# Will this change to a Trainium2 kernel pass its check?

The kernel runs 3 model parts in a row (tinystar, lstm, stablelm) on the 8 cores of one Trainium2 chip. It is written with Tile and Bass and kept as a source tree under src/, which a build step joins into one file. The check builds it, runs it in the instruction-level simulator with the race detector on, and compares the outputs with a reference. The source before the change passes.

## The change

~~~diff
--- a/src/common/stream.py
+++ b/src/common/stream.py
@@ -1,5 +1,6 @@
 RING = 10
 RUN, LONG = 512, 1536
+PAUSE = 600
 def split(out, in_, n):
     return [(out[:, i:i + n], in_[:, i:i + n]) for i in range(0, out.shape[1], n)]
 class Load:
@@ -33,6 +34,9 @@
         self.loads, self.sent = [], 0
     def add(self, loads):
         self.loads += loads
+    def behind(self, s, lane, n):
+        s.sp.wait(lane, n)
+        self.lanes.nc.sync.nop(cycle_cnt=PAUSE)
     def pump(self, s, n=1):
         for load in self.loads[self.sent:self.sent + n]:
             lane = self.rings[self.sent % RING]
--- a/src/duet.py
+++ b/src/duet.py
@@ -90,22 +90,22 @@
         low, high, y0, y1 = (0, 1), (2, 3), list(self.outputs.y0.values()), self.outputs.y1
         return (
             (self.second_drive, self.pump(3), self.drive(1, low), self.warm(2), self.turn(6)),
-            (self.drive(1, high), self.own_inputs, self.pump(2), self.drive(2, low), self.own_rows(0), self.first_rows(0), self.warm(4, 7), self.decode.prepare,
+            (self.drive(1, high), self.own_inputs, self.pump(3), self.drive(2, low), self.own_rows(0), self.first_rows(0), self.warm(4, 7), self.decode.prepare,
              self.turn(6)),
             (self.pump(2), self.drive(2, high), self.drive(3, low + high), self.fold(2)),
-            (self.pump(2), self.turned, self.qkv(0), self.qkv(1), self.own_rows(2), self.stored(*y0[:2])),
-            (self.own_columns, self.pump(4), self.rotate, self.own_rows(3), self.queries, self.scores(0), self.rows(0), self.scores(1)),
-            (self.pump(3), self.scores(2), self.qkv(2), self.rows(1), self.weigh(0), self.scores(3), self.weigh(1), self.rows(2), self.spread(0),
-             self.stored(*y0[2:4])),
-            (self.pump(1), self.mixed(0), self.rows(3), self.spread(1), self.weigh(2), self.mixed(1), self.weigh(3), self.spread(2), self.own_rows(4)),
-            (self.taken(0), self.finished(0), self.mixed(2), self.spread(3), self.own_rows(5), self.mixed(3), self.stored(*y0[4:], *y1[:2])),
+            (self.pump(3), self.turned, self.qkv(0), self.qkv(1), self.stored(*y0[:2])),
+            (self.own_columns, self.pump(3), self.rotate, self.qkv(2), self.queries, self.scores(0), self.rows(0)),
+            (self.pump(3), self.scores(1), self.own_rows(2), self.weigh(0), self.scores(2), self.rows(1), self.spread(0), self.weigh(1), self.stored(*y0[2:4])),
+            (self.pump(2), self.scores(3), self.rows(2), self.mixed(0), self.rows(3), self.weigh(2), self.spread(1), self.own_rows(3)),
+            (self.mixed(1), self.taken(0), self.finished(0), self.weigh(3), self.spread(2), self.mixed(2), self.spread(3), self.mixed(3), self.own_rows(4, 5),
+             self.stored(*y0[4:], y1[0])),
         )
     def sends(self):
         ls, sl, out = self.ls, self.sl, self.outputs
         first = lambda n, *rows: [lambda: self.exchange.to_first(*(out.rows(ls, i) for i in rows), kept=[out.tokens(ls, n)])]
         store = lambda *ns: [lambda: out.store_tokens(*ns)]
-        behind = (first(0), first(1), [], first(2) + store(0, 1), first(3, 0), first(4) + store(2, 3), first(5, 1),
-                  store(4, 5) + [lambda i=i: out.store_rows(i) for i in range(2)])
+        behind = (first(0), first(1), [], first(2) + store(0, 1), first(3, 0), first(4) + store(2, 3), first(5),
+                  store(4, 5) + [lambda: out.store_rows(0)])
         return [([lambda: self.exchange.gather(sl.x[:], ls.first[:])] if n == 2 else [], b) for n, b in enumerate(behind)]
     def run(self, outputs):
         self.outputs = outputs
@@ -115,7 +115,7 @@
             start.start_state(s, arena, c, ls)
             c.table(s, Act.Exp)
         for n, (pieces, sends) in enumerate(zip(self.pieces(), self.sends())):
-            steps.run(lanes, arena, c, ls, n, self.exchange, pieces, sends, ahead.get(n, {}))
+            steps.run(lanes, arena, c, ls, n, self.stream, self.exchange, pieces, sends, ahead.get(n, {}))
             if n == 2:
                 with Section(lanes, "statistics") as s:
                     heads.statistics(s, sl)
@@ -130,11 +130,11 @@
             self.exchange.gather(sl.mixall[half][:].rearrange("p r u b -> p r (u b)"), sl.mixt[half][:].rearrange("p u b -> p (u b)"))
         output.run(lanes, arena, sl, 0)
         output.run(lanes, arena, sl, 1)
-        rows = [outputs.rows(ls, i) for i in (2, 3)]
+        rows = [outputs.rows(ls, i) for i in (1, 2, 3)]
         last = [(sl.y2all[half][part], sl.y2[half][part], lambda r, half=half, part=part: sl.y2all[half][part, r, :], range(8))
                 for half, part in enumerate((slice(0, 64), slice(64, 128)))]
-        self.exchange.to_first(rows[0], last[0], rows[1], last[1], settle=ls.y0[:])
-        for i in (2, 3):
+        self.exchange.to_first(*rows[:2], last[0], rows[2], last[1], settle=ls.y0[:])
+        for i in (1, 2, 3):
             outputs.store_rows(i)
         for half in range(2):
             outputs.store_last(sl.y2all[half], half)
--- a/src/lstm/steps.py
+++ b/src/lstm/steps.py
@@ -1,6 +1,6 @@
 from src.common.order import Section
 from src.lstm import cell
-def run(lanes, arena, c, p, n, exchange, pieces, sends, ahead):
+def run(lanes, arena, c, p, n, stream, exchange, pieces, sends, ahead):
     i, t = divmod(n, 2)
     with Section(lanes, f"step{n}") as s:
         s.early(s.pe, arena.pairs[cell.PAIR[i]])
@@ -21,8 +21,7 @@
         s.give(p.w_back.name, s.pe)
         s.done(s.pe, p.w_back, state, arena.pairs[cell.PAIR[i]])
         s.stated = s.dve.n
-        s.sp.wait(s.dve, s.stated)
-        lanes.nc.sync.nop(cycle_cnt=600)
+        stream.behind(s, s.dve, s.stated)
         for piece in pieces:
             piece(s)
     for send in sends[0]:
--- a/src/schedule.py
+++ b/src/schedule.py
@@ -24,15 +24,15 @@
     slots = ts.slots.tensors
     for i, load in enumerate(values[12:]):
         load.over(sl.keys[i])
-    for i, slot in ((0, 5), (2, 2), (4, 3), (6, 4)):
+    for i, slot in ((0, 1), (2, 2), (4, 3), (6, 4)):
         for load in values[i:i + 2]:
             load.over(slots[slot])
     w_back, w_in, h0a, h0b, c0, b_in, b_out, w_own = lstm_load.loads(ins, c, ls)
-    for slot, loads in ((0, w_q), (1, w_k), (6, (c0, *w_v))):
+    for slot, loads in ((0, w_q), (5, w_k), (6, (c0, *w_v))):
         for load in loads:
             load.over(slots[slot])
-    return [*first, *second[:3], w_back, w_in, h0a, h0b, b_in, b_out, w_own, *second[3:], c0, *values[:2], *keys[:12], *w_q, *keys[12:15], *w_v, *w_k,
-            keys[15], *values[2:12], *w_o, *values[12:]]
+    return [*first, *second[:3], w_back, w_in, h0a, h0b, b_in, b_out, w_own, *second[3:], c0, *w_k, *keys[:12], *w_q, *keys[12:15], *w_v,
+            keys[15], *values[:12], w_o[0], *values[12:], w_o[1]]
 def run(tc, ins, outs):
     nc = tc.nc
     arena, lanes = Arena(nc), Lanes(tc, DMAS)
--- a/src/stablelm/plan.py
+++ b/src/stablelm/plan.py
@@ -2,7 +2,7 @@
 from src.common.norm import STATS
 from src.stablelm.config import BATCH, CHUNK, GROUPS, HALF, HEADS, KT, OWN, PER, ROT, RUN
 KB = 1024
-VALUES = (("ring", 45 * KB), ("ring", 18 * KB), ("ring", 27 * KB), ("ring", 36 * KB), ("raw", 0), ("ring", 0), ("keys", 0), ("keys", 8 * KB))
+VALUES = (("ring", 9 * KB), ("ring", 18 * KB), ("ring", 27 * KB), ("ring", 36 * KB), ("raw", 0), ("ring", 0), ("keys", 0), ("keys", 8 * KB))
 class Plan:
     def __init__(self, arena):
         const = arena.region("const", skip=14 * KB + 512)
@@ -16,8 +16,8 @@
         self.stack = const.take("sl_stack", [P, OWN // HEADS], BF16)
         self.place = const.take("sl_place", [P, PER], F32)
         self.quarter = const.take("sl_quarter", [P, GROUPS], F32)
-        self.w = [arena.region("ring", skip=skip * KB).take(f"sl_w{n}", [P, KT, OWN], BF16) for n, skip in (("q", 0), ("k", 9), ("v", 54))]
-        self.w_o = arena.region("ring", skip=9 * KB).take("sl_w_o", [P, KT, OWN], BF16)
+        self.w = [arena.region("ring", skip=skip * KB).take(f"sl_w{n}", [P, KT, OWN], BF16) for n, skip in (("q", 0), ("k", 45), ("v", 54))]
+        self.w_o = arena.region("ring", skip=45 * KB).take("sl_w_o", [P, KT, OWN], BF16)
         keys = arena.region("keys")
         self.keys = [keys.take(f"sl_k{i}", [P, CHUNK, P, 2], BF16) for i in range(BATCH // CHUNK)]
         keys = arena.region("keys", skip=P)
--- a/src/tinystar/layers.py
+++ b/src/tinystar/layers.py
@@ -1,16 +1,16 @@
 from src.tinystar import attend, ffn, project, start
 from src.tinystar.config import LAYERS
 def run(lanes, arena, c, p, stream, exchange, ins, vectors, y, beside):
-    gap = start.run(lanes, arena, c, p, stream, ins, *vectors, beside.vectors)
+    gap = start.run(lanes, arena, c, p, stream, ins, *vectors)
     for l in range(LAYERS):
         project.run(lanes, arena, c, p, l, stream, ((5, 0), (2, 3))[l])
         exchange.gather(p.kvall[l][:], p.kv[:])
         if l == 0:
-            start.later(lanes, arena, c, p, gap)
+            start.later(lanes, arena, c, p, gap, beside.vectors)
         attend.run(lanes, arena, c, p, l, stream, (10, 12)[l])
         if l == 0:
             start.second_vectors(lanes, arena, c, p, beside.columns)
             ffn.run(lanes, arena, c, p, l, stream, exchange, (1, 1, 0), lambda s: attend.clear(s, p))
         else:
-            ffn.run(lanes, arena, c, p, l, stream, exchange, (2, 5, 2), beside.hidden, y, beside.wait, beside.hand_over)
+            ffn.run(lanes, arena, c, p, l, stream, exchange, (2, 5, 0), beside.hidden, y, beside.wait, beside.hand_over)
 
--- a/src/tinystar/project.py
+++ b/src/tinystar/project.py
@@ -68,7 +68,7 @@
         tiles = normed(s, arena, c, p, l, G_A, B_A, x, columns)
         s.done(s.dve, p.mv, p.xn, x)
         keys_values(s, arena, p, l, tiles)
-        s.sp.wait(s.dve, s.dve.n)
+        stream.behind(s, s.dve, s.dve.n)
         stream.pump(s, loads[0])
         s.done(s.pe, p.xn, c.ident)
         w = p.slots.take()
--- a/src/tinystar/start.py
+++ b/src/tinystar/start.py
@@ -26,7 +26,7 @@
     s.done(s.dve, gap, p.mask, c.core)
     s.done(s.act, p.maskt, arena.pairs[3])
     s.done(s.pe, arena.pairs[3])
-def run(lanes, arena, c, p, stream, ins, vectors, others, more):
+def run(lanes, arena, c, p, stream, ins, vectors, others):
     nc = lanes.nc
     gap = arena.region("act", skip=36 * 1024).take("gap", [P, 2 * P], F32)
     gaps(nc, gap)
@@ -46,11 +46,11 @@
         load.other_vectors(s, ins, p, 0, others)
         load.first_vectors(s, ins, p, 1, others)
         load.other_vectors(s, ins, p, 1, others)
-        more(s)
     return gap
-def later(lanes, arena, c, p, gap):
+def later(lanes, arena, c, p, gap, more):
     with Section(lanes, "masks") as s:
         masks(s, arena, c, p, gap)
+        more(s)
         s.done(s.pe, p.mask, c.ident)
 def second_vectors(lanes, arena, c, p, more):
     with Section(lanes, "vectors") as s:
~~~

## Review

The change reorders the loads, moves the ring places of w_k, w_o and two value tiles, and moves pieces between LSTM steps. How does src/schedule.py build the load list, and which slots do the loads go over?

~~~text
$ cat -n src/schedule.py | sed -n '1,80p'
1	from src.common.arena import Arena
2	from src.common.consts import Consts
3	from src.common.exchange import Exchange
4	from src.common.order import Lanes
5	from src.common.stream import RING, Stream, split
6	from src.duet import Duet, Early
7	from src.outputs import Outputs
8	from src.lstm import load as lstm_load
9	from src.lstm.config import STEPS
10	from src.lstm.plan import Plan as LstmPlan
11	from src.stablelm import load as stablelm_load
12	from src.stablelm.keys import Keys
13	from src.stablelm.plan import Plan as StablelmPlan
14	from src.tinystar import layers as tinystar
15	from src.tinystar import load as tinystar_load
16	from src.tinystar.plan import Plan as TinystarPlan
17	SENDS = 2 + 2 * 2 + 2 + STEPS + 6 + 1 + STEPS // 2 + 2 + 2 + 1
18	DMAS = RING + 5
19	def all_loads(ins, c, ts, ls, sl):
20	    first, second = tinystar_load.loads(ins, ts, 0), tinystar_load.loads(ins, ts, 1)
21	    keys = stablelm_load.cache(sl.raw, ins["stablelm_k_past"], lambda out, src: split(out, src, 4))
22	    values = stablelm_load.cache(sl.values, ins["stablelm_v_past"], lambda out, src: split(out, src, 4))
23	    w_q, w_k, w_v, w_o = stablelm_load.weights(ins, sl)
24	    slots = ts.slots.tensors
25	    for i, load in enumerate(values[12:]):
26	        load.over(sl.keys[i])
27	    for i, slot in ((0, 5), (2, 2), (4, 3), (6, 4)):
28	        for load in values[i:i + 2]:
29	            load.over(slots[slot])
30	    w_back, w_in, h0a, h0b, c0, b_in, b_out, w_own = lstm_load.loads(ins, c, ls)
31	    for slot, loads in ((0, w_q), (1, w_k), (6, (c0, *w_v))):
32	        for load in loads:
33	            load.over(slots[slot])
34	    return [*first, *second[:3], w_back, w_in, h0a, h0b, b_in, b_out, w_own, *second[3:], c0, *values[:2], *keys[:12], *w_q, *keys[12:15], *w_v, *w_k,
35	            keys[15], *values[2:12], *w_o, *values[12:]]
36	def run(tc, ins, outs):
37	    nc = tc.nc
38	    arena, lanes = Arena(nc), Lanes(tc, DMAS)
39	    ts, ls, sl = TinystarPlan(arena), LstmPlan(arena), StablelmPlan(arena)
40	    stream = Stream(lanes)
41	    def first(s, c):
42	        tinystar_load.first(s, ins, c, ts, lanes.dma())
43	    c = Consts(lanes, arena, first, (*ts.rows, ls.b_out, sl.bias))
44	    outputs = Outputs(nc, outs, c.pid)
45	    stream.add(all_loads(ins, c, ts, ls, sl))
46	    keys, vectors = Keys(sl), [lanes.dma() for _ in range(2)]
47	    buffers = [*(t[:] for t in (*ts.kvall, *ts.htx, ts.partx, *ls.xt, *ls.state, sl.x, *sl.mixall, *sl.y2all)), *outputs.buffers()]
48	    with Exchange(tc, SENDS, buffers) as exchange:
49	        tinystar.run(lanes, arena, c, ts, stream, exchange, ins, vectors, ls.y0, Early(lanes, arena, c, ls, sl, keys, ins, vectors[1]))
50	        Duet(lanes, arena, c, ls, sl, keys, stream, exchange).run(outputs)
~~~

The list order and the slots taken over are now known: values[0:2] go over slot 5 and w_k over slot 1 before the change. How does src/duet.py define the pieces and pumps?

~~~text
$ cat -n src/duet.py | sed -n '1,80p'
1	from src.common import norm
2	from src.common.order import Section
3	from src.common.types import Act
4	from src.common.warm import warm
5	from src.lstm import cell, project, start, steps
6	from src.lstm.config import FORGET, IN
7	from src.stablelm import attend, heads, load, output
8	class Early:
9	    def __init__(self, lanes, arena, c, ls, sl, keys, ins, vectors):
10	        self.arena, self.c, self.ls, self.sl, self.keys, self.ins, self.lane = arena, c, ls, sl, keys, ins, vectors
11	    def vectors(self, s):
12	        load.small(s, self.ins, self.sl, self.lane)
13	    def columns(self, s):
14	        load.columns(s, self.arena, self.c, self.sl, 4)
15	    def hidden(self, s):
16	        self.keys.turn(s, 20)
17	    def wait(self, s):
18	        heads.shift(s, self.arena, self.c, self.sl, 0, 4)
19	        heads.fold(s, self.sl, 0)
20	    def hand_over(self, s, ready):
21	        start.turned(s, self.arena, self.c, self.ls, ready)
22	class Duet:
23	    def __init__(self, lanes, arena, c, ls, sl, keys, stream, exchange):
24	        self.lanes, self.arena, self.c, self.ls, self.sl, self.stream, self.exchange = lanes, arena, c, ls, sl, stream, exchange
25	        self.keys, self.decode, self.own = keys, attend.Decode(lanes.nc, arena, c, sl), lanes.dma()
26	    def turn(self, n):
27	        return lambda s: self.keys.turn(s, n)
28	    def pump(self, n, behind=False):
29	        def piece(s):
30	            if behind:
31	                s.sp.wait(s.dve, s.dve.n)
32	            self.stream.pump(s, n)
33	        return piece
34	    def drive(self, i, quarters, step=(0, 1)):
35	        return lambda s: cell.drive(s, self.arena, self.ls, i, quarters, step)
36	    def second_drive(self, s):
37	        self.drive(0, range(4), (1,))(s)
38	    def shift(self, s):
39	        for n in (1, 2):
40	            heads.shift(s, self.arena, self.c, self.sl, n, 3 + n)
41	    def fold(self, n):
42	        return lambda s: heads.fold(s, self.sl, n)
43	    def warm(self, n, bank=5):
44	        def piece(s):
45	            warm(s, self.arena, bank, self.c.ident[:], self.ls.w_back[:, 0, :], n)
46	            s.done(s.pe, self.c.ident)
47	        return piece
48	    def stored(self, *tensors):
49	        return lambda s: s.hold(s.dve, s.stated, *tensors)
50	    def own_inputs(self, s):
51	        project.own_columns(s, self.c, self.ls, s.dve)
52	    def own_rows(self, *steps):
53	        def piece(s):
54	            for n in steps:
55	                project.rows(s, self.arena, self.c, self.ls, n, 7, s.act)
56	        return piece
57	    def first_rows(self, n):
58	        return lambda s: project.first_rows(s, self.arena, self.ls, n, 6)
59	    def own_columns(self, s):
60	        load.own_input(s, self.c, self.sl, self.own)
61	    def qkv(self, part):
62	        return lambda s: heads.project(s, self.arena, self.c, self.sl, part)
63	    def rotate(self, s):
64	        heads.rotate(s, self.sl)
65	    def queries(self, s):
66	        heads.spread(s, self.arena, self.c, self.sl, self.decode)
67	    def scores(self, g):
68	        return lambda s: self.decode.scores(s, g)
69	    def rows(self, *groups):
70	        return lambda s: self.decode.rows(s, *groups)
71	    def weigh(self, g):
72	        return lambda s: self.decode.weigh(s, g)
73	    def spread(self, g):
74	        return lambda s: self.decode.spread(s, g)
75	    def mixed(self, g):
76	        return lambda s: self.decode.mix(s, g)
77	    def taken(self, half):
78	        def piece(s):
79	            self.decode.take(s, 2 * half)
80	            self.decode.take(s, 2 * half + 1)
~~~

What do the lower lines of src/duet.py set for the steps, the attention tail and the output?

~~~text
$ cat -n src/duet.py | sed -n '81,145p'
81	            self.decode.new_weights(s, half)
82	        return piece
83	    def finished(self, half):
84	        return lambda s: self.decode.finish(s, half)
85	    def ahead(self):
86	        return {0: {FORGET: (self.shift, self.fold(1))}, 2: {FORGET: (self.own_rows(1),), IN: (self.first_rows(1),)}}
87	    def turned(self, s):
88	        heads.turned(s, self.arena, self.c, self.sl)
89	    def pieces(self):
90	        low, high, y0, y1 = (0, 1), (2, 3), list(self.outputs.y0.values()), self.outputs.y1
91	        return (
92	            (self.second_drive, self.pump(3), self.drive(1, low), self.warm(2), self.turn(6)),
93	            (self.drive(1, high), self.own_inputs, self.pump(2), self.drive(2, low), self.own_rows(0), self.first_rows(0), self.warm(4, 7), self.decode.prepare,
94	             self.turn(6)),
95	            (self.pump(2), self.drive(2, high), self.drive(3, low + high), self.fold(2)),
96	            (self.pump(2), self.turned, self.qkv(0), self.qkv(1), self.own_rows(2), self.stored(*y0[:2])),
97	            (self.own_columns, self.pump(4), self.rotate, self.own_rows(3), self.queries, self.scores(0), self.rows(0), self.scores(1)),
98	            (self.pump(3), self.scores(2), self.qkv(2), self.rows(1), self.weigh(0), self.scores(3), self.weigh(1), self.rows(2), self.spread(0),
99	             self.stored(*y0[2:4])),
100	            (self.pump(1), self.mixed(0), self.rows(3), self.spread(1), self.weigh(2), self.mixed(1), self.weigh(3), self.spread(2), self.own_rows(4)),
101	            (self.taken(0), self.finished(0), self.mixed(2), self.spread(3), self.own_rows(5), self.mixed(3), self.stored(*y0[4:], *y1[:2])),
102	        )
103	    def sends(self):
104	        ls, sl, out = self.ls, self.sl, self.outputs
105	        first = lambda n, *rows: [lambda: self.exchange.to_first(*(out.rows(ls, i) for i in rows), kept=[out.tokens(ls, n)])]
106	        store = lambda *ns: [lambda: out.store_tokens(*ns)]
107	        behind = (first(0), first(1), [], first(2) + store(0, 1), first(3, 0), first(4) + store(2, 3), first(5, 1),
108	                  store(4, 5) + [lambda i=i: out.store_rows(i) for i in range(2)])
109	        return [([lambda: self.exchange.gather(sl.x[:], ls.first[:])] if n == 2 else [], b) for n, b in enumerate(behind)]
110	    def run(self, outputs):
111	        self.outputs = outputs
112	        lanes, arena, c, ls, sl, ahead = self.lanes, self.arena, self.c, self.ls, self.sl, self.ahead()
113	        start.send_inputs(ls, self.exchange)
114	        with Section(lanes, "start_state") as s:
115	            start.start_state(s, arena, c, ls)
116	            c.table(s, Act.Exp)
117	        for n, (pieces, sends) in enumerate(zip(self.pieces(), self.sends())):
118	            steps.run(lanes, arena, c, ls, n, self.exchange, pieces, sends, ahead.get(n, {}))
119	            if n == 2:
120	                with Section(lanes, "statistics") as s:
121	                    heads.statistics(s, sl)
122	                norm.power(lanes, c, sl, self.exchange.cc.last_trigger)
123	                with Section(lanes, "centre") as s:
124	                    heads.centre(s, sl)
125	        with Section(lanes, "mix") as s:
126	            self.taken(1)(s)
127	            self.finished(1)(s)
128	            self.own_rows(6, 7)(s)
129	        for half in range(2):
130	            self.exchange.gather(sl.mixall[half][:].rearrange("p r u b -> p r (u b)"), sl.mixt[half][:].rearrange("p u b -> p (u b)"))
131	        output.run(lanes, arena, sl, 0)
132	        output.run(lanes, arena, sl, 1)
133	        rows = [outputs.rows(ls, i) for i in (2, 3)]
134	        last = [(sl.y2all[half][part], sl.y2[half][part], lambda r, half=half, part=part: sl.y2all[half][part, r, :], range(8))
135	                for half, part in enumerate((slice(0, 64), slice(64, 128)))]
136	        self.exchange.to_first(rows[0], last[0], rows[1], last[1], settle=ls.y0[:])
137	        for i in (2, 3):
138	            outputs.store_rows(i)
139	        for half in range(2):
140	            outputs.store_last(sl.y2all[half], half)
~~~

The lines showed pumps of 2, 4, 3 and 1 in steps 3 to 6 becoming 3, 3, 3 and 2, a step-1 pump of 3, own_rows and qkv moved, and row 1 sent in the final exchange. Where does src/stablelm/plan.py place w_q, w_k, w_v, w_o, the keys and the value tiles, and how large is each?

~~~text
$ cat -n src/stablelm/plan.py | sed -n '1,80p'
1	from src.common.types import BF16, F32, P
2	from src.common.norm import STATS
3	from src.stablelm.config import BATCH, CHUNK, GROUPS, HALF, HEADS, KT, OWN, PER, ROT, RUN
4	KB = 1024
5	VALUES = (("ring", 45 * KB), ("ring", 18 * KB), ("ring", 27 * KB), ("ring", 36 * KB), ("raw", 0), ("ring", 0), ("keys", 0), ("keys", 8 * KB))
6	class Plan:
7	    def __init__(self, arena):
8	        const = arena.region("const", skip=14 * KB + 512)
9	        self.rows = const.take("sl_rows", [2 * KT, P], BF16)
10	        self.gain = const.take("sl_gain", [P, KT], F32)
11	        self.shift = const.take("sl_shift", [P, KT], BF16)
12	        self.shifted = const.take("sl_shifted", [P, 6], F32)
13	        self.bias = const.take("sl_bias", [P, 3 * OWN], BF16)
14	        self.cs16 = const.take("sl_cs16", [P, 4, ROT], BF16)
15	        self.cs = const.take("sl_cs", [P, 4, ROT], F32)
16	        self.stack = const.take("sl_stack", [P, OWN // HEADS], BF16)
17	        self.place = const.take("sl_place", [P, PER], F32)
18	        self.quarter = const.take("sl_quarter", [P, GROUPS], F32)
19	        self.w = [arena.region("ring", skip=skip * KB).take(f"sl_w{n}", [P, KT, OWN], BF16) for n, skip in (("q", 0), ("k", 9), ("v", 54))]
20	        self.w_o = arena.region("ring", skip=9 * KB).take("sl_w_o", [P, KT, OWN], BF16)
21	        keys = arena.region("keys")
22	        self.keys = [keys.take(f"sl_k{i}", [P, CHUNK, P, 2], BF16) for i in range(BATCH // CHUNK)]
23	        keys = arena.region("keys", skip=P)
24	        self.raw = [keys.take(f"sl_raw{i}", [P, CHUNK, RUN], BF16) for i in range(BATCH // CHUNK)]
25	        places = [(name, skip + at) for name, skip in VALUES for at in (0, 4 * KB)]
26	        self.values = [arena.region(name, skip=skip).take(f"sl_v{i}", [P, CHUNK, RUN], BF16) for i, (name, skip) in enumerate(places)]
27	        early = arena.region("act")
28	        self.x = early.take("sl_x", [P, 8, P // 2 + STATS], F32)
29	        self.xown = early.take("sl_xown", [P, OWN], BF16)
30	        self.mv = early.take("sl_mv", [P, 2], F32)
31	        self.rstd = early.take("sl_rstd", [P, 1], F32)
32	        self.stat = early.take("sl_stat", [P, 8, GROUPS], F32)
33	        self.ht = arena.region("act", skip=26112).take("sl_ht", [P, KT // 2, P], BF16)
34	        early = arena.region("act", skip=26112 + 4 * KB)
35	        self.qkv = early.take("sl_qkv", [P, 3 * OWN], F32)
36	        self.rot = early.take("sl_rot", [P, 2, 8 * 2 * ROT], F32)
37	        self.qd = early.take("sl_qd", [P, OWN], BF16)
38	        self.qx = early.take("sl_qx", [P, 2, HEADS, BATCH], BF16)
39	        assert early.at <= arena.region("act", skip=36 * KB).at
40	        late = arena.region("act", skip=8 * KB)
41	        self.y2all = [late.take(f"sl_y2all{i}", [P, 8, OWN], BF16) for i in range(2)]
42	        self.xn = arena.region("act", skip=43904).take("sl_xn", [P, HALF], BF16)
43	        dead = arena.region("const", skip=2 * KB)
44	        self.scores = dead.take("sl_scores", [P, GROUPS, P], F32)
45	        self.back = dead.take("sl_back", [P, GROUPS, P], BF16)
46	        self.weights = dead.take("sl_weights", [P, GROUPS, P], BF16)
47	        self.px = [dead.take(f"sl_px{g}", [P, 2, 8, PER], BF16) for g in range(GROUPS)]
48	        self.conv = dead.take("sl_conv", [P, 2, P], F32)
49	        assert dead.at <= arena.region("const", skip=11 * KB).at
50	        late = arena.region("act", skip=16 * KB)
51	        self.m1 = late.take("sl_m1", [P, HEADS, P], BF16)
52	        self.mix32 = late.take("sl_mix32", [P, OWN], F32)
53	        self.mixb = late.take("sl_mixb", [P, OWN], BF16)
54	        self.mixt = [late.take(f"sl_mixt{i}", [P, 2, P // 2], BF16) for i in range(2)]
55	        self.y2 = [late.take(f"sl_y2{i}", [P, OWN], BF16) for i in range(2)]
56	        late = arena.region("act", skip=3 * KB)
57	        self.mixall = [late.take(f"sl_mixall{i}", [P, 8, 2, P // 2], BF16) for i in range(2)]
~~~

How are regions and successive tiles over the same bytes defined in src/common/arena.py?

~~~text
$ cat -n src/common/arena.py | sed -n '1,70p'
1	from src.common.types import BF16, F32, P, U8
2	KB = 1024
3	SIZES = {F32: 4, BF16: 2, U8: 1}
4	REGIONS = {
5	    "const": (0, 17 * KB),
6	    "act": (17 * KB, 47616),
7	    "ring": (17 * KB + 47616, 63 * KB),
8	    "raw": (80 * KB + 47616, 16 * KB),
9	    "keys": (96 * KB + 47616, 64 * KB + 128),
10	}
11	END = 160 * KB + 47616 + 128
12	class Region:
13	    def __init__(self, arena, name, start, size):
14	        self.arena, self.name, self.at, self.end = arena, name, start, start + size
15	    def take(self, name, shape, dtype):
16	        size = SIZES[dtype]
17	        for n in shape[1:]:
18	            size *= n
19	        at = self.at
20	        self.at += -(-size // 32) * 32
21	        assert self.at <= self.end, f"{name} ends {self.at - self.end} bytes behind region {self.name}"
22	        return self.arena.place(name, shape, dtype, at)
23	class Arena:
24	    def __init__(self, nc):
25	        self.nc = nc
26	        self.base = -(-nc.sbuf_base // 32) * 32
27	        self.slab = nc.alloc_sbuf_tensor("arena", [P, END + 32], U8)
28	        self.pairs = [nc.alloc_psum_tensor(f"banks{2 * i}{2 * i + 1}", [P, 1024], F32) for i in range(4)]
29	    def place(self, name, shape, dtype, at):
30	        return self.nc.alloc_sbuf_tensor_at(name, list(shape), dtype, offset=self.base + at)
31	    def region(self, name, skip=0):
32	        start, size = REGIONS[name]
33	        return Region(self, name, start + skip, size - skip)
34	    def bank(self, i, n=1):
35	        first = i % 2 * 512
36	        return self.pairs[i // 2][:, first:first + 512 * n]
37	    def bank16(self, i, n=1):
38	        return self.bank(i, n).bitcast(BF16)
~~~

What do rows and first_rows in src/lstm/project.py read and write?

~~~text
$ cat -n src/lstm/project.py | sed -n '1,60p'
1	import concourse.bass as bass
2	from src.common import moves
3	from src.common.norm import beside, features
4	from src.common.types import P
5	from src.lstm.config import AHEAD, FT, KT, PER, SEQS
6	FIRST = (slice(0, SEQS), slice(SEQS, P))
7	def own_columns(s, c, p, lane):
8	    copy = s.lanes.nc.scalar.copy if lane is s.act else s.lanes.nc.vector.tensor_copy
9	    for i, n in enumerate(AHEAD):
10	        src = p.xt[i][:].rearrange("p r (n f b) -> p n f r b", f=FT, b=PER)[:, :, bass.ds(c.pid % FT, 1)]
11	        out = p.xown[:, i:i + n, :].rearrange("p n (f r b) -> p n f r b", f=1, r=8)
12	        lane.mark(copy(out, src))
13	    lane.mark(copy(p.natural[:].rearrange("p (b r) -> p r b", r=8), c.ident[0:SEQS, 0:SEQS].rearrange("p (r b) -> p r b", r=8)))
14	    s.give(p.xown.name, lane)
15	    s.hand(lane, p.xown, p.natural)
16	    s.done(lane, c.ident, *p.xt)
17	def rows(s, arena, c, p, n, bank, lane):
18	    nc, i, t = s.lanes.nc, *divmod(n, 2)
19	    ps = arena.bank(bank)[0:SEQS, 0:P]
20	    s.claim(s.pe, bank, p.xown.name)
21	    for k in range(KT):
22	        nc.tensor.matmul(ps, lhsT=p.state[n][:, k, :], rhs=p.w_own[:, k, :], start=k == 0, stop=False)
23	    nc.tensor.matmul(ps, lhsT=p.xown[:, n, :], rhs=c.ident[:], start=False, stop=False)
24	    k = s.pe.mark(nc.tensor.matmul(ps, lhsT=c.ones[:, 0:SEQS], rhs=p.b_out[:], start=False, stop=True))
25	    s.done(s.pe, p.w_own, p.state[n], p.xown, p.b_out, c.ident, c.ones, arena.pairs[bank // 2])
26	    k = moves.copy_after(s, lane, p.y1[i][:, t, :], ps, (s.pe, k))
27	    s.give(bank, lane, k)
28	    s.give(("rows", n), lane, k)
29	    s.hand(lane, p.y1[i])
30	    s.done(lane, arena.pairs[bank // 2])
31	def first_rows(s, arena, p, n, bank):
32	    nc, part = s.lanes.nc, FIRST[n]
33	    ps = arena.bank(bank)[part, 0:P]
34	    s.claim(s.pe, bank, ("rows", n))
35	    n = s.pe.mark(nc.tensor.matmul(ps, lhsT=p.natural[:, 0:part.stop - part.start], rhs=p.y1[0][:, n, :], start=True, stop=True))
36	    out = p.first[part, :]
37	    s.give(bank, s.dve, moves.copy_after(s, s.dve, features(out), ps, (s.pe, n)))
38	    s.dve.wait_self()
39	    s.dve.mark(nc.vector.bn_stats(beside(out), features(out)))
40	    s.hand(s.pe, p.y1[0])
41	    s.done(s.pe, p.natural, arena.pairs[bank // 2])
42	    s.hand(s.dve, p.first)
43	    s.done(s.dve, arena.pairs[bank // 2])
~~~

Where does src/lstm/plan.py place the LSTM tiles, and do they share the ring, raw or keys regions?

~~~text
$ cat -n src/lstm/plan.py | sed -n '1,60p'
1	from src.common.types import BF16, F32, P
2	from src.common.norm import STATS
3	from src.lstm.config import AHEAD, FT, HID, KT, PER, SEQS, STEPS
4	class Plan:
5	    def inputs(self, n, k):
6	        src = self.xt[0] if n == 0 else self.xt[1]
7	        return src[:].rearrange("p r (n f b) -> p n f r b", f=FT, b=PER)[:, max(n - 1, 0), k]
8	    def __init__(self, arena):
9	        early = arena.region("act", skip=3072)
10	        self.xt = [early.take(f"ls_xt{i}", [P, 8, n * FT * PER], BF16) for i, n in enumerate(AHEAD)]
11	        act = arena.region("act", skip=12 * 1024)
12	        self.state = [act.take(f"ls_state{i}", [P, KT, SEQS], BF16) for i in range(STEPS)]
13	        h0t = act.at
14	        self.h0t = act.take("ls_h0t", [P, KT, SEQS], BF16)
15	        self.xown = arena.place("ls_xown", [P, STEPS, SEQS], BF16, h0t)
16	        act = arena.region("act", skip=36 * 1024)
17	        self.send = [act.take(f"ls_send{i}", [P, SEQS], BF16) for i in range(2)]
18	        self.cell = [act.take(f"ls_cell{i}", [P, SEQS], F32) for i in range(2)]
19	        self.gate = act.take("ls_gate", [P, 4, SEQS], F32)
20	        self.prod = act.take("ls_prod", [P, 2, SEQS], F32)
21	        self.xsend = act.take("ls_xsend", [P, STEPS, FT, PER], BF16)
22	        self.y1 = [act.take(f"ls_y1{i}", [SEQS, 2, P], BF16) for i in range(4)]
23	        self.y0 = arena.region("act", skip=46080).take("y0", [P, FT * P], BF16)
24	        const = arena.region("const", skip=11 * 1024)
25	        self.w_own = const.take("ls_w_own", [P, KT, P], BF16)
26	        self.b_out = const.take("ls_b_out", [P, P], BF16)
27	        self.b_in = const.take("ls_b_in", [4, P], BF16)
28	        self.b_gate = const.take("ls_b_gate", [P, 4], F32)
29	        self.natural = const.take("ls_natural", [SEQS, SEQS], BF16)
30	        raw = arena.region("raw")
31	        self.w_in = raw.take("ls_w_in", [P, KT, 4 * P], BF16)
32	        self.w_back = raw.take("ls_w_back", [P, KT, 4 * P], BF16)
33	        keys = arena.region("keys", skip=60 * 1024 + P)
34	        self.h0 = [keys.take(f"ls_h0{i}", [SEQS, HID // 2], BF16) for i in range(2)]
35	        late = arena.region("ring", skip=62 * 1024)
36	        self.c0 = late.take("ls_c0", [SEQS, P], BF16)
37	        self.first = late.take("ls_first", [P, P // 2 + STATS], F32)
~~~

Which banks and weights do project, rotate, turned and centre use in src/stablelm/heads.py?

~~~text
$ cat -n src/stablelm/heads.py | sed -n '1,80p'
1	from src.common import moves, norm
2	from src.common.types import Act, P, Alu, Axis
3	from src.stablelm.config import BATCH, E, EPS, GROUPS, HEADS, KT, OWN, PER, ROT
4	TURNED = (range(0, 5), range(5, 8))
5	def statistics(s, p):
6	    norm.finish_stats(s, p, EPS, p.x, norm.beside(p.x[:]))
7	def centre(s, p):
8	    out, x = p.xn[:].rearrange("p (r n) -> p r n", n=P), norm.features(p.x[:])
9	    ready = [norm.centre(s, out[:, 4 * h:4 * h + 4], x[:, 4 * h:4 * h + 4], p) for h in range(2)]
10	    s.done(s.dve, p.mv, p.rstd, p.xn, p.x)
11	    return max(ready)
12	def turned(s, arena, c, p):
13	    for h, lane in enumerate((s.dve, s.act)):
14	        tiles = TURNED[h]
15	        s.claim(s.pe, 6 + h)
16	        n = moves.turn(s, c, arena.bank16(6 + h), [p.xn[:, k * P:(k + 1) * P] for k in tiles])
17	        out = p.ht[:, tiles[0]:tiles[-1] + 1, :].rearrange("p k b -> p (k b)")
18	        moves.copy_after(s, lane, out, arena.bank16(6 + h)[:, 0:len(tiles) * P], (s.pe, n))
19	        s.give(6 + h, lane)
20	        s.give(("ht", h), lane)
21	        s.done(lane, p.ht, arena.pairs[3])
22	    s.done(s.pe, p.xn, c.ident, arena.pairs[3])
23	def shift(s, arena, c, p, n, bank):
24	    nc, w = s.lanes.nc, p.w[n]
25	    ps = arena.bank(bank)[:, 0:2]
26	    s.claim(s.pe, bank)
27	    s.arrived(s.pe, w)
28	    for h in range(2):
29	        for k in range(KT):
30	            last = nc.tensor.matmul(ps[:, h:h + 1], lhsT=w[:, k, h * P:(h + 1) * P], rhs=p.shift[:, k:k + 1], start=k + h == 0, stop=k + h == KT,
31	                                    skip_group_check=True)
32	    s.give(w.name, s.pe, s.pe.mark(last))
33	    s.dve.wait(s.pe, s.pe.n)
34	    col = p.shifted[:, 2 * n:2 * n + 2]
35	    s.give(bank, s.dve, moves.copy(s, s.dve, col, ps))
36	    s.dve.wait_self()
37	    for h in range(2):
38	        out = p.bias[:, n * OWN + h * P:n * OWN + (h + 1) * P]
39	        s.dve.mark(nc.vector.scalar_tensor_tensor(out, c.ident[:], col[:, h:h + 1], out, Alu.mult, Alu.add))
40	    s.done(s.pe, w, p.shift, arena.pairs[bank // 2])
41	    s.done(s.dve, p.bias, p.shifted, c.ident, arena.pairs[bank // 2])
42	def fold(s, p, n):
43	    nc, w = s.lanes.nc, p.w[n]
44	    s.claim(s.act, w.name)
45	    for k in range(KT // 2):
46	        s.dve.wait(s.act, s.act.mark(nc.scalar.activation(w[:, k, :], w[:, k, :], Act.Identity, scale=p.gain[:, k:k + 1])))
47	        high = p.gain[:, KT // 2 + k:KT // 2 + k + 1]
48	        s.dve.mark(nc.vector.scalar_tensor_tensor(w[:, k, :], w[:, KT // 2 + k, :], high, w[:, k, :], Alu.mult, Alu.add))
49	    for lane in (s.act, s.dve):
50	        s.done(lane, w, p.gain)
51	def project(s, arena, c, p, n):
52	    nc = s.lanes.nc
53	    bank, cols = 6 + n % 2, slice(n * OWN, (n + 1) * OWN)
54	    s.claim(s.pe, bank)
55	    ps = arena.bank(bank)[:, 0:OWN]
56	    for h in range(2):
57	        s.claim(s.pe, ("ht", h))
58	        for k in TURNED[h]:
59	            nc.tensor.matmul(ps, lhsT=p.ht[:, k, :], rhs=p.w[n][:, k, :], start=k == 0, stop=False)
60	    k = s.pe.mark(nc.tensor.matmul(ps, lhsT=c.ones[:, 0:P], rhs=p.bias[:, cols], start=False, stop=True))
61	    s.give(p.w[n].name, s.pe, k)
62	    lane = s.dve if n % 2 else s.act
63	    s.give(bank, lane, moves.copy_after(s, lane, p.qkv[:, cols], ps, (s.pe, k)))
64	    s.give("qkv", lane)
65	    s.hand(s.pe, p.ht)
66	    s.done(s.pe, p.w[n], p.bias, c.ones, arena.pairs[3])
67	    s.done(lane, p.qkv, arena.pairs[3])
68	def rotate(s, p):
69	    nc = s.lanes.nc
70	    x = p.qkv[:, 0:2 * OWN].rearrange("p (h t r) -> p h t r", h=2 * HEADS, r=ROT)[:, :, 0:2, :]
71	    a, b = (p.rot[:, i, :].rearrange("p (h t r) -> p h t r", t=2, r=ROT) for i in range(2))
72	    s.claim(s.dve, "qkv")
73	    s.dve.wait_self()
74	    s.dve.mark(nc.vector.tensor_tensor(a, x, p.cs[:, 0:2, :].unsqueeze(1).to_broadcast([P, 2 * HEADS, 2, ROT]), Alu.mult))
75	    for t in range(2):
76	        one = p.cs[:, 2 + t:3 + t, :].to_broadcast([P, 2 * HEADS, ROT])
77	        s.dve.mark(nc.vector.tensor_tensor(b[:, :, t, :], x[:, :, 1 - t, :], one, Alu.mult))
78	    s.dve.wait_self()
79	    n = s.dve.mark(nc.vector.tensor_tensor(x, a, b, Alu.add))
80	    s.dve.wait_self()
~~~

What do mix, take, new_weights and finish in src/stablelm/attend.py need from earlier pieces, and what banks do they use?

~~~text
$ cat -n src/stablelm/attend.py | sed -n '80,159p'
80	        s.act.wait(s.dve, s.dve.n)
81	        for h in range(HEADS):
82	            rows = slice(h * PER, (h + 1) * PER)
83	            moves.copy(s, s.dve if h < 2 else s.act, out[rows, h], src[rows])
84	        for lane in (s.act, s.dve):
85	            self.note(s, lane, "spread", g)
86	            s.done(lane, p.stat, p.weights, p.back, p.px[g])
87	    def mix(self, s, g):
88	        nc, p, bank = self.nc, self.p, MIX[g]
89	        s.claim(s.pe, bank)
90	        self.follow(s, s.pe, "spread", g)
91	        ps = self.arena.bank(bank)[:, 0:8 * PER]
92	        for b in range(g * PER, (g + 1) * PER):
93	            values, at = p.values[b // CHUNK], b % PER * 8
94	            s.arrived(s.pe, values)
95	            for pair in range(2):
96	                last = nc.tensor.matmul(ps[:, at:at + 8], lhsT=values[:, b % CHUNK, pair * P:(pair + 1) * P], rhs=p.px[g][:, pair, :, b % PER],
97	                                        start=at == 0 and pair == 0, stop=b % PER == PER - 1 and pair == 1, skip_group_check=True)
98	        s.pe.mark(last)
99	        self.note(s, s.pe, "mixed", g)
100	        s.done(s.pe, p.px[g], self.arena.pairs[bank // 2], *p.values[PARTS * g:PARTS * (g + 1)])
101	    def take(self, s, g):
102	        p, pair = self.p, self.arena.pairs[MIX[g] // 2]
103	        src = self.arena.bank(MIX[g])[:, 0:8 * PER].rearrange("p (b h s) -> p s h b", h=HEADS, s=2)
104	        for t, lane in enumerate((s.act, s.dve)):
105	            rows = slice(t * E, (t + 1) * E)
106	            self.follow(s, lane, "mixed", g)
107	            moves.copy(s, lane, p.m1[rows, :, g * PER:(g + 1) * PER], src[rows, t])
108	            self.note(s, lane, "taken", g)
109	            s.give(MIX[g], lane)
110	            s.done(lane, p.m1, pair)
111	    def new_weights(self, s, half):
112	        rows = slice(half * 64, half * 64 + 64)
113	        for g in (2 * half, 2 * half + 1):
114	            self.follow(s, s.dve, "spread", g)
115	        s.dve.wait_self()
116	        s.claim(s.pe, 6)
117	        s.give(6, s.dve, regroup(s, self.p, self.arena.bank(6), self.p.stat[:, 5, :], self.p.stat[:, 6, :], half, rows))
118	    def finish(self, s, half):
119	        nc, p = self.nc, self.p
120	        rows = slice(half * 64, half * 64 + 64)
121	        for g in (2 * half, 2 * half + 1):
122	            self.follow(s, s.pe, "taken", g)
123	        s.claim(s.pe, 2 + half)
124	        ps = self.arena.bank(2 + half)[rows, 0:OWN]
125	        for h in range(HEADS):
126	            last = nc.tensor.matmul(ps[:, h * E:(h + 1) * E], lhsT=p.m1[:, h, rows], rhs=p.stack[:], start=h == 0, stop=h == 3, skip_group_check=True)
127	        n = s.pe.mark(last)
128	        s.done(s.pe, self.arena.pairs[1])
129	        heads = lambda t: t.rearrange("p (h e) -> p h e", e=E)
130	        new = heads(p.qkv[rows, 2 * OWN:])
131	        s.claim(s.dve, "qkv")
132	        s.dve.wait_self()
133	        s.dve.mark(nc.vector.tensor_tensor(heads(p.mix32[rows, :]), new, p.stat[rows, 6, :].unsqueeze(2).to_broadcast([64, HEADS, E]), Alu.mult))
134	        s.dve.wait_self()
135	        s.dve.wait(s.pe, n)
136	        n = s.dve.mark(nc.vector.tensor_tensor(p.mixb[rows, :], p.mix32[rows, :], ps, Alu.add))
137	        s.done(s.dve, self.arena.pairs[1])
138	        s.claim(s.pe, 7)
139	        s.pe.wait(s.dve, n)
140	        out = self.arena.bank16(7)[:, 0:P]
141	        n = moves.turn(s, self.c, out, [p.mixb[rows, u * P:(u + 1) * P] for u in range(2)], rows)
142	        s.give(7, s.dve, moves.copy_after(s, s.dve, p.mixt[half][:].rearrange("p u b -> p (u b)"), out, (s.pe, n)))
143	        s.done(s.pe, p.m1, p.stack, p.mixb, self.c.ident, self.arena.pairs[3])
144	        s.alone(self.c, s.dve, p.mixt[half])
145	        s.done(s.dve, p.mix32, p.mixb, p.stat, p.qkv, self.arena.pairs[3])
~~~

The plans put sl_m1 at act 16 KB, with sl_mix32 and sl_mixb after it, while ls_state begins at act 12 KB, and after the change w_o shares slot 5 with w_k. What are the sizes SEQS and KT that fix these extents?

~~~text
$ grep -rnE '^[A-Z][A-Z_0-9, ]* = ' src
src/main.py:2:EIGHT = ("core_a", "core_b", "hbm")
src/outputs.py:4:TOKENS = ((0, 1), (2, 3), (4,), (5,), (6,), (7,))
src/tinystar/config.py:1:LAYERS = 2
src/tinystar/config.py:2:TOKENS, D, HEADS, E, FFN = 1024, 768, 12, 64, 3072
src/tinystar/config.py:3:KT = D // 128
src/tinystar/config.py:4:UT = FFN // 2 // 128
src/tinystar/config.py:5:BLOCKS = UT // KT
src/tinystar/config.py:6:EPS = 1e-5
src/tinystar/config.py:7:SCALE = 0.125
src/tinystar/config.py:8:NEG = -1e30
src/tinystar/config.py:9:JT = 8
src/tinystar/config.py:10:PARTS = (slice(0, 512), slice(512, D))
src/tinystar/config.py:11:GROUPS, PER = 3, 4
src/tinystar/config.py:12:ROWS = 32
src/tinystar/config.py:13:G_A, B_A, G_M, B_M, B_UP, B_Q, B_KV = 0, 6, 12, 18, 24, 36, 48
src/tinystar/config.py:14:VECTORS = 49
src/tinystar/project.py:7:Q_BANKS = (4, 5, 1, 2, 3, 6)
src/tinystar/ffn.py:7:UP_BANKS = (4, 5, 0, 1, 4, 5)
src/tinystar/attend.py:6:FIRST = {3: 0, 2: 6, 1: 2, 0: 2}
src/tinystar/attend.py:7:LATER = {3: 0, 1: 2, 2: 0, 0: 2}
src/tinystar/attend.py:8:UNITS = ((6, 7), (4, 5), (3,), (2,), (1,), (0,))
src/schedule.py:17:SENDS = 2 + 2 * 2 + 2 + STEPS + 6 + 1 + STEPS // 2 + 2 + 2 + 1
src/schedule.py:18:DMAS = RING + 5
src/common/norm.py:4:STATS = 6
src/common/arena.py:2:KB = 1024
src/common/arena.py:3:SIZES = {F32: 4, BF16: 2, U8: 1}
src/common/arena.py:4:REGIONS = {
src/common/arena.py:11:END = 160 * KB + 47616 + 128
src/common/stream.py:1:RING = 10
src/common/stream.py:2:RUN, LONG = 512, 1536
src/common/exchange.py:4:NODE = 128
src/common/types.py:2:F32, BF16, U8 = mybir.dt.float32, mybir.dt.bfloat16, mybir.dt.uint8
src/common/types.py:4:CORES = 8
src/common/types.py:5:P = 128
src/common/types.py:6:GROUPS = [list(range(CORES))]
src/lstm/config.py:1:STEPS, SEQS, HID = 8, 96, 1024
src/lstm/config.py:2:KT = HID // 128
src/lstm/config.py:3:FT = 6
src/lstm/config.py:4:FIRST_I, PER = 32, 12
src/lstm/config.py:5:IN, FORGET, CELL, OUT = range(4)
(65 lines in all)
~~~

SEQS is 96 and lstm KT is 8, so ls_state4 lies at act 12288+4*8*96*2=18432, just where sl_mixb begins at 16384+1024+1024 if OWN is 256; new step 7 runs finished(0) before own_rows(4, 5). What are the exact values of OWN, HEADS, E, BATCH and KT in the stablelm configuration?

~~~text
$ grep -rnE = src/stablelm/config.py
1:BATCH, D, HEADS, E, PAST = 128, 2048, 4, 64, 128
2:HALF = D // 2
3:KT = D // 128
4:OWN = HEADS * E
5:RUN = 4 * E
6:GROUPS, PER = 4, 32
7:CHUNK = 8
8:PARTS = PER // CHUNK
9:ROT = 8
10:EPS = 1e-6
11:SCALE = 0.125
~~~

HEADS is 4 and OWN is 256, so sl_m1 takes 1024 bytes, sl_mix32 1024 and sl_mixb begins at 18432, the first byte of ls_state4; its reader own_rows(4) now comes later. Does any interpreter or detector file in lib/concourse name a read through a name whose bytes were last written through another?

~~~text
$ grep -rnE '([Uu]ninitiali[sz]ed (read|memory|SBUF|byte)|read of (un|memory)|[Ii]nvalid read|reads? .*(another|other|different) (tensor|name|alloc)|UNINIT|wrong tensor|tensor that wrote|mismatched.*tensor)' lib/concourse
(library or docs, not printed)
~~~

bass_interp_rust.pyi line 462 says the simulator by default raises when bytes are unwritten or another tensor's. The tinystar pump sites and slot cursors were not worked through and stay open. Does the check report the read of ls_state4 behind finished(0)?

## Verdict

1. The change moves own_rows(4) from step 6 to step 7, behind taken(0) and finished(0).
2. lstm/plan.py: ls_state begins at act 12288; one state takes 8*96*2=1536 bytes, so ls_state4 is at 12288+4*1536=18432 to 19968. stablelm/plan.py: from 16384 come sl_m1 (4*128*2=1024) and sl_mix32 (256*4=1024), so sl_mixb is at 18432 to 18944 and sl_mixt0 at 18944 to 19200.
3. Before, PE read state 4 in step 6, ahead of these writes. Now finish(0) first writes mixb rows 0 to 63 and mixt0 by DVE (attend.py lines 136, 142), then project.py line 22 reads state 4. The claim of bank 7 (given at attend.py line 142) orders PE behind the mixt0 copy, so no race: the read meets another tensor's bytes.
4. own_rows(2) and own_rows(3), now in steps 5 and 6, still precede sl_m1, which take(0) puts over states 2 and 3. State 5 starts at 19968, above mixt.
5. Pumps sum alike: minus 2 in the last ffn, plus 1, plus 1, minus 1, plus 1. The listed tail gives values[10:12] and w_o[0] in step 4, behind qkv(0) and qkv(1), readers of w_q and w_k; this rests on the old total being exact, which stays open.
6. The final send carries y1 row 1; the number of sends is unchanged. The moved vector loads stay open, likely harmless. Step 3 decides.

Forecast: bad read.

## The check

~~~text
tile_stack_tinystar_lstm_stablelm.py: 35 modules, 1794 lines
E   concourse.bass_interp.WorkerFailure: Worker process crashed during simulation: 1 (exit code 1), 2 (exit code 1), 3 (exit code 1), 4 (exit code 1), 5 (exit code 1), 6 (exit code 1), 7 (exit code 1), 8 (exit code 1)
E   Worker 1 raised RuntimeError: Attempt to read data for sbuf tensor timed_kernel/ls_state4_150 (id: 63) accessed memory that's potentially conflicting with
E     - timed_kernel/sl_mixb_264 (debug: Some(OpDebugInfo(OpDebugInfoData { op_name: None, tensorizer_id: None, filename: Some("tile_stack_tinystar_lstm_stablelm.py"), lineno: Some(40), bass_funcname: Some("common_arena__Arena.place"), kernel_name: Some("test_tile_stack_tinystar_lstm_stablelm:timed_kernel"), 
E    [len(self.mem_ids) = 191]
E   caused by RuntimeError: in instruction I-5084: OpDebugInfo(OpDebugInfoData { op_name: None, tensorizer_id: None, filename: Some("tile_stack_tinystar_lstm_stablelm.py"), lineno: Some(415), bass_funcname: Some("lstm_project__rows"), kernel_name: Some("test_tile_stack_tinystar_lstm_stablelm:timed_kernel"), 
E   (The other workers' errors are in this exception's `raised`, and on stderr.)
1 failed
~~~

## Finding the cause

The check confirmed a bad read: rows in src/lstm/project.py read ls_state4 on bytes last written through sl_mixb. The patch puts own_rows(4) back into step 6, behind own_rows(3), and leaves own_rows(5) in step 7. The earlier open points, the tinystar pump total and the moved vector loads, remain open. Does the changed kernel pass with this order?

The message names a read of ls_state4, issued by rows in src/lstm/project.py, that meets sl_mixb. ls_state4 takes act bytes 12288+4*1536=18432 to 19968, and sl_mixb takes 16384+1024+1024=18432 to 18944. The change moved own_rows(4) out of step 6 and into step 7 as own_rows(4, 5). In step 7, finished(0) writes sl_mixb on DVE at line 136 of src/stablelm/attend.py before PE reads state 4 at line 22 of src/lstm/project.py. Before the change, step 6 read state 4 one section ahead of that write. State 5 begins at 19968, above sl_mixt1, which ends at 18944+2*256=19456, so own_rows(5) may stay in step 7.

~~~diff
--- a/src/duet.py
+++ b/src/duet.py
@@ -96,8 +96,8 @@
             (self.pump(3), self.turned, self.qkv(0), self.qkv(1), self.stored(*y0[:2])),
             (self.own_columns, self.pump(3), self.rotate, self.qkv(2), self.queries, self.scores(0), self.rows(0)),
             (self.pump(3), self.scores(1), self.own_rows(2), self.weigh(0), self.scores(2), self.rows(1), self.spread(0), self.weigh(1), self.stored(*y0[2:4])),
-            (self.pump(2), self.scores(3), self.rows(2), self.mixed(0), self.rows(3), self.weigh(2), self.spread(1), self.own_rows(3)),
-            (self.mixed(1), self.taken(0), self.finished(0), self.weigh(3), self.spread(2), self.mixed(2), self.spread(3), self.mixed(3), self.own_rows(4, 5),
+            (self.pump(2), self.scores(3), self.rows(2), self.mixed(0), self.rows(3), self.weigh(2), self.spread(1), self.own_rows(3, 4)),
+            (self.mixed(1), self.taken(0), self.finished(0), self.weigh(3), self.spread(2), self.mixed(2), self.spread(3), self.mixed(3), self.own_rows(5),
              self.stored(*y0[4:], y1[0])),
         )
     def sends(self):
~~~

The read of ls_state4 now ends in step 6, ahead of the write of sl_mixb in step 7, so that message should disappear. The kernel likely passes; the pump total and the moved vector loads were not fully worked through and carry the remaining risk.

~~~text
tile_stack_tinystar_lstm_stablelm.py: 35 modules, 1794 lines
Relative error of output 0 in the simulator: 4.566e-03
Relative error of output 1 in the simulator: 4.889e-03
Relative error of output 2 in the simulator: 6.002e-03
1 passed
~~~

## Why

The change moved own_rows(4) in src/duet.py from step 6 to step 7, behind finished(0). ls_state4 starts at act byte 12288+4*1536=18432, and sl_mixb starts at 16384+1024+1024=18432, so they share 512 bytes per partition. In the changed step 7, finish in src/stablelm/attend.py writes sl_mixb before rows in src/lstm/project.py reads ls_state4; the failed run names this read and sl_mixb. sl_mixt0, at 18944 to 19200, also lies on ls_state4, but the runs do not isolate its share. Moving own_rows(4) back into step 6, with own_rows(5) left in step 7, passed.

In these runs, reading ls_state4 through own_rows(4) in step 6, ahead of finished(0) in step 7, held, and reading it in step 7 behind finished(0) failed.

Read before the verdict: src/schedule.py:1-80, src/duet.py:1-80, src/duet.py:81-145, src/stablelm/plan.py:1-80, src/common/arena.py:1-70, src/lstm/project.py:1-60, src/lstm/plan.py:1-60, src/stablelm/heads.py:1-80, src/stablelm/attend.py:80-159.
